# Will this change to a Trainium2 kernel pass its check?

The kernel runs 3 model parts in a row (tinyllama, hgrn, minicpm2) on the 8 cores of one Trainium2 chip. It is written with Tile and Bass and kept as a source tree under src/, which a build step joins into one file. The check builds it, runs it in the instruction-level simulator with the race detector on, and compares the outputs with a reference. The source before the change passes.

## The change

~~~diff
--- a/src/common/stream.py
+++ b/src/common/stream.py
@@ -1,7 +1,7 @@
 from src.common.order import Mark
 class Load:
-    def __init__(self, name, shape, pieces, calm=False):
-        self.name, self.shape, self.pieces, self.calm = name, shape, pieces, calm
+    def __init__(self, name, shape, pieces, calm=False, aside=()):
+        self.name, self.shape, self.pieces, self.calm, self.aside, self.aside_mark = name, shape, pieces, calm, aside, None
         self.after, self.freed, self.mark, self.tile = [], None, None, None
     def bytes(self):
         n = 2
@@ -58,6 +58,14 @@
             else:
                 self.sent += 1
                 x.mark = self._send(x, x.pieces, self.sems[self.sent % self.SEMS])
+    def send_aside(self, engine, *names):
+        sem, count = self.cx.tc.alloc_semaphore("aside"), 0
+        for x in (self.loads[n] for n in names):
+            assert not x.after and x.aside_mark is None, x.name
+            for part, source in x.aside:
+                engine.dma_start(out=part(x.tile), in_=source).then_inc(sem, 16)
+                count += 16
+            x.aside_mark = Mark(sem, count)
     def _send(self, x, pieces, sem):
         sp, count = self.cx.nc.sync, self.counts.get(sem.name, 0)
         if count:
@@ -73,8 +81,8 @@
     def get(self, name):
         self.advance()
         x = self.loads[name]
-        assert x.mark is not None, f"{name} has not been sent for"
-        return x.tile, x.mark
+        assert x.mark is not None and (x.aside_mark or not x.aside), f"{name} has not been sent for"
+        return x.tile, [x.mark, x.aside_mark] if x.aside else x.mark
     def free(self, name, *marks):
         self.loads[name].freed = marks
         self.advance()
--- a/src/schedule.py
+++ b/src/schedule.py
@@ -41,6 +41,7 @@
     run(entries[0])
     t_weights.rotary(cx, t.p, slice(1, 3))
     cx.consts.load_own()
+    cx.stream.send_aside(cx.nc.scalar, "w_gate", "w_up")
     cx.exchange.open()
     t.own.load()
     t_weights.own_columns(cx, t.p)
@@ -73,10 +74,12 @@
     keep_warm(cx, 2, "wo")
     step(attends[1])
     t.own.turn()
-    step(x1s[0], attends[2])
-    run(x1s[0], attends[1], outputs[1])
+    run(x1s[0])
+    step(attends[2])
+    run(attends[1], outputs[1])
     step(attends[2], attends[2])
     run(attends[2], outputs[2])
+    keep_warm(cx, 10, "w_gate")
     t_in.join_columns(cx, t)
     weave(ins[0], x1s[1], pause(3), x1s[2])
     t.vectors.load(t.vectors.cleared)
@@ -101,9 +104,9 @@
     gates, h.x1s = ([f(cx, h, i) for i in three] for f in (h_gates.gates, h_output.finish))
     part = cx.exchange.ends("part")
     weave(gates[0], pause(4), t.ends[2])
+    t_out.send_rows(cx, t)
     h.msg_free, h.flow_free = cx.exchange.ends("y0"), [t.y0[2]]
     weave(gates[1], pause(4), h_output.output(cx, h, 0, 0, *part))
-    t_out.send_rows(cx, t)
     weave(gates[2], pause(2), h.x1s[0])
     run(h_output.output(cx, h, 1, 1, *part))
 def recurrence_feed_forward(cx, h):
--- a/src/tinyllama/ffn_in.py
+++ b/src/tinyllama/ffn_in.py
@@ -12,9 +12,9 @@
     if b == 2 * WHOLE:
         half, _ = cx.stream.get("gu_half")
         return (lambda k: half[:, k, :]), s.half
-    w, here = cx.stream.get(("w_gate", "w_up")[b % 2])
-    c = 128 * (b // 2)
-    return (lambda k: w[:, k, c : c + 128]), here
+    up, c = (b // 4, b % 4) if b < 8 else (b - 8, 4)
+    w, here = cx.stream.get(("w_gate", "w_up")[up])
+    return (lambda k: w[:, k, 128 * c : 128 * c + 128]), here
 def ffn_in(cx, s, i):
     nc, p = cx.nc, s.p
     x, arrived = p.x1all[i], s.x1all[i]
@@ -25,7 +25,7 @@
     marks = {}
     for b in range(2 * WHOLE + 1):
         block, here = _block(cx, s, b)
-        (bank, free), at = ((g, u)[b % 2], b // 2) if b < 8 else (rest, b - 8)
+        (bank, free), at = ((g, u)[b // 4], b % 4) if b < 8 else (rest, b - 8)
         waits = [*free, here, arrived]
         marks[b] = cx.pe.tick(chain(cx, bank.f[:, T * at : T * at + T], [(block(k), x_tiles[k]) for k in range(16)], {0: waits}))
         if b == 4:
--- a/src/tinyllama/weights.py
+++ b/src/tinyllama/weights.py
@@ -8,7 +8,7 @@
     x = [Load(f"x{i}", [128, D], [(lambda t: t[:], ins["x"][T * i : T * i + T, :])]) for i in range(TILES)]
     view = lambda n: ins[n].rearrange("(p j) n -> p (j n)", j=STEP)
     qkv = [Load(n, [128, 16, w], [(lambda t: t[:].rearrange("p j n -> p (j n)"), view(n))]) for n, w in (("w_q", QUERY), ("w_k", KEYS), ("w_v", KEYS))]
-    gu = [Load(n, [128, 16, FF], _rows_of_x1(ins[n])) for n in ("w_gate", "w_up")]
+    gu = [Load(n, [128, 16, FF], *(lambda low, high: (low, False, high))(*_rows_of_x1(ins[n]))) for n in ("w_gate", "w_up")]
     down = ins["w_down"][0 : 128 * WHOLE, :].rearrange("(k p) n -> p k n", p=128)
     wd = [Load(f"wd{j}", [128, 2, D], cut([(lambda t: t[:], down[:, 2 * j : 2 * j + 2, :])], 1), calm=True) for j in range(2)]
     wd.append(Load("wd2", [128, 2, D], [(lambda t: t[:, 0, :], down[:, 4, :]), (lambda t: t[0:HALF, 1, :], ins["w_down"][128 * WHOLE : FF, :])], calm=True))
@@ -23,10 +23,11 @@
         *wd,
     ]
 def _rows_of_x1(w):
-    out = [(lambda t: t[:].rearrange("p (c h) n -> p c h n", h=2)[:, :, 0], w[0:NEXT_D, :].rearrange("(c r) n -> r c n", r=NEXT)[0:128])]
+    out = [], []
     for c in range(8):
+        out[0].append((lambda t, c=c: t[:, 2 * c], w[NEXT * c : NEXT * c + 128, :]))
         for h, row in enumerate((NEXT * c + 128, NEXT_D + REST * c)):
-            out.append((lambda t, c=c, h=h: t[64 * h : 64 * h + 64, 2 * c + 1], w[row : row + REST, :]))
+            out[h].append((lambda t, c=c, h=h: t[64 * h : 64 * h + 64, 2 * c + 1], w[row : row + REST, :]))
     return out
 def gain_pieces(ins):
     return [(0, slice(0, D), ins["g_a"][:])]
~~~

## Review

The diff sends part of w_gate and w_up from a second engine with a new semaphore named "aside", and get then returns a list of two marks. The file of the first hunk is src/common/stream.py. How are the tiles of the loads placed, and who hands out the semaphores?

~~~text
$ cat -n src/common/stream.py | sed -n '1,80p'
1	from src.common.order import Mark
2	class Load:
3	    def __init__(self, name, shape, pieces, calm=False):
4	        self.name, self.shape, self.pieces, self.calm = name, shape, pieces, calm
5	        self.after, self.freed, self.mark, self.tile = [], None, None, None
6	    def bytes(self):
7	        n = 2
8	        for x in self.shape[1:]:
9	            n *= x
10	        return -(-n // 32) * 32
11	class Pad:
12	    def __init__(self, size):
13	        self.size = size
14	class Gate:
15	    def __init__(self, mark):
16	        self.mark = mark
17	class Stream:
18	    SEMS = 14
19	    def __init__(self, cx, loads):
20	        self.cx, self.queue = cx, [x for x in loads if not isinstance(x, Pad)]
21	        self.loads = {x.name: x for x in loads if isinstance(x, Load)}
22	        self.sems = [cx.tc.alloc_semaphore(f"stream{k}") for k in range(self.SEMS)]
23	        self.calm_sems = [cx.tc.alloc_semaphore(f"calm{k}") for k in range(2)]
24	        self.counts, self.sent = {}, 0
25	        size = cx.arena.end["ring"] - cx.arena.start["ring"]
26	        head, live = 0, []
27	        for x in loads:
28	            if isinstance(x, Pad):
29	                head += x.size
30	            if not isinstance(x, Load):
31	                continue
32	            if head + x.bytes() > size:
33	                head = 0
34	            lo, hi = head, head + x.bytes()
35	            x.after = [y for a, b, y in live if a < hi and lo < b]
36	            left = [(a, min(b, lo), y) for a, b, y in live if a < lo] + [(max(a, hi), b, y) for a, b, y in live if b > hi]
37	            live = left + [(lo, hi, x)]
38	            x.tile = cx.arena.tile("ring", x.name, x.shape, at=lo)
39	            head = hi
40	    def advance(self):
41	        cx, nc = self.cx, self.cx.nc
42	        while self.queue and self._may_go(self.queue[0]):
43	            x = self.queue.pop(0)
44	            if isinstance(x, Gate):
45	                cx.hold(nc.sync, x.mark())
46	                continue
47	            if callable(x):
48	                x()
49	                continue
50	            if not x.pieces:
51	                x.mark = [m for y in x.after for m in y.freed]
52	                continue
53	            for y in x.after:
54	                cx.hold(nc.sync, *y.freed)
55	            if x.calm:
56	                for n, piece in enumerate(x.pieces):
57	                    x.mark = [x.mark[-1] if n else None, self._send(x, [piece], self.calm_sems[n % 2])]
58	            else:
59	                self.sent += 1
60	                x.mark = self._send(x, x.pieces, self.sems[self.sent % self.SEMS])
61	    def _send(self, x, pieces, sem):
62	        sp, count = self.cx.nc.sync, self.counts.get(sem.name, 0)
63	        if count:
64	            self.cx.hold(sp, Mark(sem, count))
65	        for part, source in pieces:
66	            source = source(sp) if callable(source) else source
67	            sp.dma_start(out=part(x.tile), in_=source).then_inc(sem, 16)
68	            count += 16
69	        self.counts[sem.name] = count
70	        return Mark(sem, count)
71	    def _may_go(self, x):
72	        return x.mark() is not None if isinstance(x, Gate) else callable(x) or all(y.freed is not None for y in x.after)
73	    def get(self, name):
74	        self.advance()
75	        x = self.loads[name]
76	        assert x.mark is not None, f"{name} has not been sent for"
77	        return x.tile, x.mark
78	    def free(self, name, *marks):
79	        self.loads[name].freed = marks
80	        self.advance()
~~~

Line 35 places each load's predecessors in x.after, line 38 places the tile in the ring, and lines 54 to 60 hold nc.sync before sending; line 77 returns x.mark. The lines do not show who allocates the semaphores behind tc.alloc_semaphore. From line 1, the import of Mark: what does order.py make of a list of marks inside a list of waits?

~~~text
$ cat -n src/common/order.py | sed -n '1,70p'
1	from collections import namedtuple
2	Mark = namedtuple("Mark", "sem value section", defaults=(None,))
3	class Progress:
4	    def __init__(self, cx, name):
5	        self.cx, self.sem, self.count = cx, cx.tc.alloc_semaphore(name), 0
6	    def tick(self, inst):
7	        inst.then_inc(self.sem, 1)
8	        self.count += 1
9	        return self.now()
10	    def now(self):
11	        return Mark(self.sem, self.count, self.cx.section) if self.count else None
12	class Holds:
13	    def __init__(self, cx):
14	        self.cx, self.passed = cx, {}
15	    def __call__(self, engine, *marks):
16	        for m in marks:
17	            if isinstance(m, list):
18	                self(engine, *m)
19	                continue
20	            if m is None or m.section not in (None, self.cx.section):
21	                continue
22	            key = engine.engine, m.sem.name, m.section
23	            if self.passed.get(key, 0) < m.value:
24	                engine.wait_ge(m.sem, m.value)
25	                self.passed[key] = m.value
26	def run(*stages):
27	    for s in stages:
28	        for _ in s:
29	            pass
30	def step(*stages):
31	    for s in stages:
32	        next(s, None)
33	def pause(gaps):
34	    for _ in range(gaps):
35	        yield
36	def at_gap(stage, *args):
37	    stage(*args)
38	    yield
39	def weave(main, *others):
40	    left = list(others)
41	    for _ in main:
42	        while left:
43	            if next(left[0], left) is left:
44	                left.pop(0)
45	                continue
46	            break
47	    run(*left)
~~~

Lines 16 to 19 flatten nested lists, and lines 22 to 25 keep a passed value per engine, semaphore name and section. In the diff, w_gate gets value 128 and w_up 256 on one semaphore (8 pieces of 16 each), so a wait at 128 may be reachable by w_up increments. Who else takes w_gate, w_up, the name aside or semaphores, and who calls get and keep_warm?

~~~text
$ grep -rnE 'w_gate|w_up|aside|alloc_semaphore|stream\.get|keep_warm|gu_half|\.scalar\b.*dma|"ring"|Progress\(' src
src/minicpm2/warm.py:4:    w, here = cx.stream.get("wqkv3")
src/minicpm2/output.py:7:    w, here = cx.stream.get("wo3")
src/minicpm2/values.py:6:    v, here = cx.stream.get("v3")
src/minicpm2/project.py:11:    w, here = cx.stream.get("wqkv3")
src/minicpm2/weights.py:18:        calm("wgu3", [128, 12, 2 * FF], paired(ins["w_gate"], 0, FF, OWN) + paired(ins["w_up"], FF, FF, OWN), 2),
src/minicpm2/weights.py:25:    sem = cx.tc.alloc_semaphore("minicpm2_rotary")
src/minicpm2/ffn.py:10:    w, here = cx.stream.get("wgu3")
src/minicpm2/ffn.py:31:    w, here = cx.stream.get("wd3")
src/minicpm2/cache.py:8:    k, here = cx.stream.get("k3")
src/minicpm2/scores.py:8:    k, _ = cx.stream.get("k3")
src/schedule.py:47:    x, here = cx.stream.get("x0")
src/schedule.py:53:    keep_warm(cx, 9)
src/schedule.py:55:    keep_warm(cx, 3)
src/schedule.py:58:    keep_warm(cx, 2)
src/schedule.py:65:    keep_warm(cx, 3)
src/schedule.py:71:    keep_warm(cx, 7, "wo")
src/schedule.py:73:    keep_warm(cx, 2, "wo")
src/schedule.py:94:def keep_warm(cx, count, name="w_q"):
src/schedule.py:95:    w, here = cx.stream.get(name)
src/common/arena.py:4:    "ring": 121600,
src/common/stream.py:22:        self.sems = [cx.tc.alloc_semaphore(f"stream{k}") for k in range(self.SEMS)]
src/common/stream.py:23:        self.calm_sems = [cx.tc.alloc_semaphore(f"calm{k}") for k in range(2)]
src/common/stream.py:25:        size = cx.arena.end["ring"] - cx.arena.start["ring"]
src/common/stream.py:38:            x.tile = cx.arena.tile("ring", x.name, x.shape, at=lo)
src/common/order.py:5:        self.cx, self.sem, self.count = cx, cx.tc.alloc_semaphore(name), 0
src/common/consts.py:14:        nc, sem = self.cx.nc, self.cx.tc.alloc_semaphore(dst.name.split("/")[-1] + "_in")
src/common/consts.py:16:        nc.scalar.dma_start(out=dst[:], in_=src[:, :]).then_inc(sem, 16)
src/common/vectors.py:12:        sem = self.cx.tc.alloc_semaphore(self.name + "_in")
src/common/exchange.py:17:        arrived, done = (cx.tc.alloc_semaphore(f"{name}_{end}") for end in ("in", "out"))
src/common/exchange.py:25:        arrived, done = (cx.tc.alloc_semaphore(f"{name}_{end}") for end in ("in", "out"))
src/common/context.py:11:        self.pe, self.act, self.dve, self.pool = self.counters = [Progress(self, n) for n in ("pe", "act", "dve", "pool")]
src/tinyllama/ffn_out.py:8:    w = [cx.stream.get(f"wd{j}") for j in range(3)]
src/tinyllama/output.py:8:    w, here = cx.stream.get("wo")
src/tinyllama/project.py:11:        w, here = cx.stream.get(n)
src/tinyllama/weights.py:11:    gu = [Load(n, [128, 16, FF], _rows_of_x1(ins[n])) for n in ("w_gate", "w_up")]
src/tinyllama/weights.py:22:        Load("gu_half", [128, 16, 2 * HALF], []),
src/tinyllama/weights.py:41:    pool, sem = cx.nc.gpsimd, cx.tc.alloc_semaphore("xown_in")
src/tinyllama/weights.py:47:    ins, sem = cx.inputs("tinyllama"), cx.tc.alloc_semaphore(f"rotary{tiles.start}_in")
src/tinyllama/weights.py:50:        cx.nc.scalar.dma_start(out=p.cs[:, tiles, j, :], in_=src).then_inc(sem, 16)
src/tinyllama/ffn_in.py:6:    half, room = cx.stream.get("gu_half")
(56 lines in all)
~~~

The wait at 128 turns on whether DMAs issued by one engine complete in order. Which pages speak of the completion order of DMAs on one queue, and of semaphore races?

~~~text
$ grep -rnE '(in order|out of order|complet|FIFO|ordering).*(queue|DMA|dma)|(queue|DMA|dma).*(in order|out of order|FIFO|ordering|complet)|semaphore race|[Ss]em.*race' docs
(library or docs, not printed)
~~~

src/ has w_gate and w_up loaded only through weights.py:11 among the tinyllama lines, and keep_warm takes a name at schedule.py:94. In docs/, trainium-docs/engines/05-dma-engines.md:131 and 152 treat queue order and shared counts, and 152 warns of two DMAs in flight on one semaphore. From the hunks of schedule.py: what stands between send_aside and the first get of w_gate, and does anything wait for 256 first?

~~~text
$ cat -n src/schedule.py | sed -n '28,107p'
28	        with cx.critical("decode_last"):
29	            m_ffn.ffn_out(cx, m)
30	            cx.exchange.finish()
31	            arrived(cx, [m.p.y2all], [m.y2all])
32	        cx.nc.sync.dma_start(out=outs[2][:, :], in_=flat(m.p.y2all))
33	def prompt(cx, t, h, m):
34	    three = range(3)
35	    projects, attends, outputs, x1s, ins, outs, t.ends = ([f(cx, t, i) for i in three] for f in (t_project.project, t_attend.attend, t_output.output, t_output.finish, t_in.ffn_in, t_out.ffn_out, t_out.finish))
36	    entries = [t_entry.entry(cx, t, i) for i in three]
37	    cx.stream.advance()
38	    t.vectors.clear()
39	    cx.consts.identity(t.gains.load, lambda: t_weights.rotary(cx, t.p, slice(0, 1)), cx.consts.load_mask)
40	    t.gains.turn()
41	    run(entries[0])
42	    t_weights.rotary(cx, t.p, slice(1, 3))
43	    cx.consts.load_own()
44	    cx.exchange.open()
45	    t.own.load()
46	    t_weights.own_columns(cx, t.p)
47	    x, here = cx.stream.get("x0")
48	    warm(cx, 8, x[:, 0:512], here)
49	    cx.stream.free("x0", *t.x_read[0], cx.pe.now())
50	    t_weights.shape_rotary(cx, t.p, slice(0, 1))
51	    step(projects[0], projects[0])
52	    cx.consts.shape_mask()
53	    keep_warm(cx, 9)
54	    run(projects[0])
55	    keep_warm(cx, 3)
56	    step(attends[0], entries[1], entries[1], attends[0])
57	    t_weights.shape_rotary(cx, t.p, slice(1, 3))
58	    keep_warm(cx, 2)
59	    step(projects[1], attends[0])
60	    run(entries[1])
61	    cx.stream.free("x1", *t.x_read[1])
62	    step(projects[1])
63	    run(attends[0])
64	    step(entries[2])
65	    keep_warm(cx, 3)
66	    run(outputs[0], projects[1])
67	    step(entries[2], projects[2], attends[1])
68	    run(entries[2])
69	    cx.stream.free("x2", *t.x_read[2])
70	    step(projects[2], attends[1])
71	    keep_warm(cx, 7, "wo")
72	    run(projects[2])
73	    keep_warm(cx, 2, "wo")
74	    step(attends[1])
75	    t.own.turn()
76	    step(x1s[0], attends[2])
77	    run(x1s[0], attends[1], outputs[1])
78	    step(attends[2], attends[2])
79	    run(attends[2], outputs[2])
80	    t_in.join_columns(cx, t)
81	    weave(ins[0], x1s[1], pause(3), x1s[2])
82	    t.vectors.load(t.vectors.cleared)
83	    h_weights.bias(cx, h.p)
84	    m_weights.rotary(cx, m.p)
85	    run(ins[1])
86	    t.vectors.turn()
87	    h_weights.forget_bias(cx, h)
88	    m_weights.shape_rotary(cx, m.p)
89	    run(ins[2])
90	    run(outs[0])
91	    run(outs[1])
92	    weave(outs[2], pause(1), t.ends[0])
93	    run(t.ends[1])
94	def keep_warm(cx, count, name="w_q"):
95	    w, here = cx.stream.get(name)
96	    warm(cx, count, w[:].rearrange("p k n -> p (k n)")[:, 0:512], here)
97	def recurrence(cx, t, h):
98	    three = range(3)
99	    h.glu_done, h.trail_free = t.glu_done, [t.down[2]]
100	    h_gates.join_columns(cx, h)
101	    gates, h.x1s = ([f(cx, h, i) for i in three] for f in (h_gates.gates, h_output.finish))
102	    part = cx.exchange.ends("part")
103	    weave(gates[0], pause(4), t.ends[2])
104	    h.msg_free, h.flow_free = cx.exchange.ends("y0"), [t.y0[2]]
105	    weave(gates[1], pause(4), h_output.output(cx, h, 0, 0, *part))
106	    t_out.send_rows(cx, t)
107	    weave(gates[2], pause(2), h.x1s[0])
~~~

From the hunk of ffn_in.py: which marks do the blocks wait for in the new block order, how is the list from get used, and does any reader after b == 4 rely on the old order of gate and up blocks?

~~~text
$ cat -n src/tinyllama/ffn_in.py | sed -n '1,70p'
1	from src.common.glu import glu_columns
2	from src.common.norm import gathered_root, row
3	from src.common.pipes import chain
4	from src.tinyllama.config import D, FF, HALF, T, WHOLE
5	def join_columns(cx, s):
6	    half, room = cx.stream.get("gu_half")
7	    for j, n in enumerate(("w_gate", "w_up")):
8	        w, here = cx.stream.get(n)
9	        cx.hold_pool(here, *room)
10	        s.half = cx.pool.tick(cx.nc.gpsimd.tensor_copy(half[:, :, HALF * j : HALF * j + HALF], w[:, :, 128 * WHOLE : FF]))
11	def _block(cx, s, b):
12	    if b == 2 * WHOLE:
13	        half, _ = cx.stream.get("gu_half")
14	        return (lambda k: half[:, k, :]), s.half
15	    w, here = cx.stream.get(("w_gate", "w_up")[b % 2])
16	    c = 128 * (b // 2)
17	    return (lambda k: w[:, k, c : c + 128]), here
18	def ffn_in(cx, s, i):
19	    nc, p = cx.nc, s.p
20	    x, arrived = p.x1all[i], s.x1all[i]
21	    cols = p.cols[:, 9 + 3 * (i % 2) : 12 + 3 * (i % 2)]
22	    r = gathered_root(cx, cols, x[:], 8, D, 128, arrived)
23	    x_tiles = [x[:, k // 2, T * (k % 2) : T * (k % 2) + T] for k in range(16)]
24	    g, u, rest = (cx.arena.wide.take() for _ in range(3))
25	    marks = {}
26	    for b in range(2 * WHOLE + 1):
27	        block, here = _block(cx, s, b)
28	        (bank, free), at = ((g, u)[b % 2], b // 2) if b < 8 else (rest, b - 8)
29	        waits = [*free, here, arrived]
30	        marks[b] = cx.pe.tick(chain(cx, bank.f[:, T * at : T * at + T], [(block(k), x_tiles[k]) for k in range(16)], {0: waits}))
31	        if b == 4:
32	            line = row(cx, p.row[i][:], cols[:, 2:3], r)
33	        if b == 7:
34	            blocks = lambda v: v.rearrange("p (b t) -> p b t", t=T)
35	            read, s.glu_done = glu_columns(cx, p.glu, blocks(p.hid[i][:, 0:512]), blocks(g[0].f), blocks(u[0].f), p.row[i][:], 4, 128, marks[7], line, s.glu_done)
36	            cx.arena.wide.give(g[0], read)
37	            cx.arena.wide.give(u[0], read)
38	        if b < 2 * WHOLE:
39	            yield
40	    if i == 2:
41	        for load in ("w_gate", "w_up", "gu_half"):
42	            cx.stream.free(load, marks[2 * WHOLE])
43	    f, hid, one = rest[0].f, p.hid[i], lambda v: v.unsqueeze(1)
44	    glu_columns(cx, p.glu, one(hid[:, 512:640]), one(f[:, 0:128]), one(f[:, 128:256]), p.row[i][:], 1, 128, marks[10], line, s.glu_done)
45	    read, s.glu_done = glu_columns(cx, p.glu, one(hid[0:64, 640:768]), one(f[0:64, 256:384]), one(f[64:128, 256:384]), p.row[i][:], 1, 64, cx.dve.now())
46	    cx.arena.wide.give(rest[0], read)
47	    s.hid[i] = s.glu_done
~~~

From the hunk of weights.py: what stands before w_gate and w_up in the order of the ring, so that their bytes may be shared with an earlier load, and how did the pieces cover the tile before the change?

~~~text
$ cat -n src/tinyllama/weights.py | sed -n '1,60p'
1	from concourse import bass
2	from src.common.order import Mark
3	from src.common.rows import cut, plain
4	from src.common.stream import Load, Pad
5	from src.common.types import ALU
6	from src.tinyllama.config import D, FF, HALF, KEYS, NEXT, NEXT_D, OWN, QUERY, REST, STEP, T, TILES, WHOLE
7	def loads(cx, ins):
8	    x = [Load(f"x{i}", [128, D], [(lambda t: t[:], ins["x"][T * i : T * i + T, :])]) for i in range(TILES)]
9	    view = lambda n: ins[n].rearrange("(p j) n -> p (j n)", j=STEP)
10	    qkv = [Load(n, [128, 16, w], [(lambda t: t[:].rearrange("p j n -> p (j n)"), view(n))]) for n, w in (("w_q", QUERY), ("w_k", KEYS), ("w_v", KEYS))]
11	    gu = [Load(n, [128, 16, FF], _rows_of_x1(ins[n])) for n in ("w_gate", "w_up")]
12	    down = ins["w_down"][0 : 128 * WHOLE, :].rearrange("(k p) n -> p k n", p=128)
13	    wd = [Load(f"wd{j}", [128, 2, D], cut([(lambda t: t[:], down[:, 2 * j : 2 * j + 2, :])], 1), calm=True) for j in range(2)]
14	    wd.append(Load("wd2", [128, 2, D], [(lambda t: t[:, 0, :], down[:, 4, :]), (lambda t: t[0:HALF, 1, :], ins["w_down"][128 * WHOLE : FF, :])], calm=True))
15	    return [
16	        x[0],
17	        *qkv,
18	        *x[1:],
19	        Load("wo", [128, 2, D], plain(ins["w_o"])),
20	        Pad(5632),
21	        *gu,
22	        Load("gu_half", [128, 16, 2 * HALF], []),
23	        *wd,
24	    ]
25	def _rows_of_x1(w):
26	    out = [(lambda t: t[:].rearrange("p (c h) n -> p c h n", h=2)[:, :, 0], w[0:NEXT_D, :].rearrange("(c r) n -> r c n", r=NEXT)[0:128])]
27	    for c in range(8):
28	        for h, row in enumerate((NEXT * c + 128, NEXT_D + REST * c)):
29	            out.append((lambda t, c=c, h=h: t[64 * h : 64 * h + 64, 2 * c + 1], w[row : row + REST, :]))
30	    return out
31	def gain_pieces(ins):
32	    return [(0, slice(0, D), ins["g_a"][:])]
33	def own_pieces(cx, ins):
34	    g = ins["g_m"]
35	    return [
36	        (0, slice(0, 128), lambda e: g[bass.ds(cx.pid(e) * NEXT, 128)]),
37	        (1, slice(0, 64), lambda e: g[bass.ds(cx.pid(e) * NEXT + 128, 64)]),
38	        (1, slice(64, 128), lambda e: g[bass.ds(cx.pid(e) * REST + NEXT_D, 64)]),
39	    ]
40	def own_columns(cx, p):
41	    pool, sem = cx.nc.gpsimd, cx.tc.alloc_semaphore("xown_in")
42	    x, pid = cx.inputs("tinyllama")["x"].rearrange("(i p) n -> p i n", p=T), cx.pid(cx.nc.gpsimd)
43	    pool.dma_start(out=p.xown[:, :, 0:NEXT], in_=x[:, :, bass.ds(pid * NEXT, NEXT)]).then_inc(sem, 16)
44	    pool.dma_start(out=p.xown[:, :, NEXT:OWN], in_=x[:, :, bass.ds(pid * REST + NEXT_D, REST)]).then_inc(sem, 16)
45	    p.xown_in = Mark(sem, 32)
46	def rotary(cx, p, tiles):
47	    ins, sem = cx.inputs("tinyllama"), cx.tc.alloc_semaphore(f"rotary{tiles.start}_in")
48	    for j, n in enumerate(("cos", "sin")):
49	        src = ins[n].rearrange("(i p) e -> p i e", p=128)[:, tiles]
50	        cx.nc.scalar.dma_start(out=p.cs[:, tiles, j, :], in_=src).then_inc(sem, 16)
51	    p.cs_in[tiles.start] = Mark(sem, 32)
52	def shape_rotary(cx, p, tiles):
53	    dve = cx.nc.vector
54	    cx.hold(dve, p.cs_in[tiles.start])
55	    for h in range(2):
56	        half = slice(32 * h, 32 * h + 32)
57	        cx.dve.tick(dve.tensor_copy(p.cos[:, tiles, half], p.cs[:, tiles, 0, :]))
58	        end = cx.dve.tick(dve.tensor_scalar(p.sin[:, tiles, half], p.cs[:, tiles, 1, :], (-1.0, 1.0)[h], None, ALU.mult))
59	    p.ready.update({i: end for i in range(tiles.start, tiles.stop)})
~~~

The grep of docs/ pointed to 05-dma-engines.md:152 on one semaphore shared by two DMAs in flight. Where does the simulator in lib/concourse report a race on a semaphore?

~~~text
$ grep -rnE '[Ss]emaphore.{0,30}race|race.{0,40}[Ss]em|different increments|unordered inc|inc.{0,40}not ordered' lib/concourse
(library or docs, not printed)
~~~

The lib/ search pointed to bass_interp.py:2868, a replay by a race detector. schedule.py:42 to 80 shows no get of w_gate or w_up before the added keep_warm and join_columns; whether the engines behind those waits could first meet 256 is open. Which lines of lib/concourse name the detector and the order it gives to DMA increments and waits?

~~~text
$ grep -rnE 'race_detector|RaceDetector|detect_race|class .*Race|(ambiguous|non-monotonic|out.of.order).*(sem|inc)|sem.*(ambiguous|non-monotonic|out.of.order)' lib/concourse
(library or docs, not printed)
~~~

Open from the hunks are what warm and chain do with a list as the mark, and what send_rows and its neighbours read and write now that it comes before gates[1]. Which lines define and use them?

~~~text
$ grep -rnE 'def (warm|hold|hold_pool|chain|send_rows|ends|finish|send|open)\b|msg_free|flow_free|\.y0\b|"y0"|"part"|wait_ge|allow_race|race' src
src/states.py:28:    h.y0T, h.y0, h.trailed, h.done, h.gate_free = t.y0T, t.y0, [None, None], [None, None], [None, None]
src/schedule.py:102:    part = cx.exchange.ends("part")
src/schedule.py:104:    h.msg_free, h.flow_free = cx.exchange.ends("y0"), [t.y0[2]]
src/common/order.py:24:                engine.wait_ge(m.sem, m.value)
src/common/pipes.py:2:def warm(cx, count, rhs, *after):
src/common/pipes.py:8:def chain(cx, out, pairs, waits=None):
src/common/exchange.py:38:    def open(self):
src/common/exchange.py:42:    def ends(self, *kinds):
src/common/exchange.py:44:    def finish(self):
src/common/context.py:30:    def hold_pool(self, *marks):
src/tinyllama/ffn_out.py:18:def finish(cx, s, i):
src/tinyllama/ffn_out.py:21:    y = p.y0[i]
src/tinyllama/ffn_out.py:23:    s.y0[i] = end = cx.dve.tick(nc.vector.tensor_tensor(y[:], bank.f[:, 0:256], p.x1[:, i, :], ALU.add))
src/tinyllama/ffn_out.py:29:def send_rows(cx, s):
src/tinyllama/ffn_out.py:31:    for y, every in zip(s.p.y0, s.p.mixed):
src/tinyllama/ffn_out.py:34:    s.rows = [cx.exchange.to_first("rows", pairs, *s.y0.values())]
src/tinyllama/output.py:13:def finish(cx, s, i):
src/tinyllama/plan.py:25:    p.y0 = [tile("flow", f"y0_{i}", [128, 256]) for i in three]
src/hgrn/ffn_out.py:9:def finish(cx, s, i):
src/hgrn/ffn_out.py:15:def send_rows(cx, s, tiles, *after):
src/hgrn/output.py:13:def finish(cx, s, i):
src/hgrn/output.py:15:    cx.hold_pool(s.y0[i], p.b_o_in, *s.flow_free)
src/hgrn/output.py:16:    res = cx.pool.tick(nc.gpsimd.tensor_tensor(p.res[:, i, :], p.y0[i][:, 0:OWN], p.b_o[:], ALU.add))
src/hgrn/output.py:19:            cx.hold_pool(*s.msg_free)
src/hgrn/output.py:28:    cx.hold(nc.scalar, *s.msg_free)
src/hgrn/plan.py:5:    p = SimpleNamespace(junk=before.junk, glu=before.glu, row=before.row, y0=before.y0)
~~~

The lib/ search showed a SemaphoreRace class at race_detector.pyi:42 but not the rule it applies; the src/ search showed send_rows at ffn_out.py:29 handing y0 marks to exchange.to_first, with ends at exchange.py:42. The bodies of warm and chain in pipes.py stay unread. How do to_first and ends make their semaphores and waits, so that the moved send could change msg_free?

~~~text
$ cat -n src/common/exchange.py | sed -n '1,60p'
1	from functools import reduce
2	from operator import and_
3	from concourse.replica_groups import get_cc_xor_peer_info
4	from src.common.order import Mark
5	from src.common.types import F32, I32
6	NODE = 128
7	class Exchange:
8	    ARRIVALS = 16
9	    def __init__(self, cx):
10	        self.cx, self.sent = cx, []
11	    def gather(self, name, every, mine, *after):
12	        return self._send(name, every, mine, after, repeat="R p f -> S p R f")
13	    def scatter(self, name, every, mine, *after):
14	        return self._send(name, every, mine, after, rearrange="R p (S f) -> S p R f")
15	    def _send(self, name, every, mine, after, **pattern):
16	        cx, pool = self.cx, self.cx.nc.gpsimd
17	        arrived, done = (cx.tc.alloc_semaphore(f"{name}_{end}") for end in ("in", "out"))
18	        cx.hold(pool, *after)
19	        pool.remote_dma_broadcast_einops(every.bitcast(I32), mine.bitcast(I32), remote_sem=arrived, local_sem=done, **pattern)
20	        end = Mark(done, pool.remote_dma_broadcast_local_sem_inc)
21	        self.sent.append((name, end))
22	        return Mark(arrived, self.ARRIVALS)
23	    def to_first(self, name, tiles, *after):
24	        cx, pool = self.cx, self.cx.nc.gpsimd
25	        arrived, done = (cx.tc.alloc_semaphore(f"{name}_{end}") for end in ("in", "out"))
26	        cx.hold(pool, *after)
27	        for arm in pool.switch_core_id(n=NODE):
28	            routes = [get_cc_xor_peer_info(arm.logical - arm.logical % 8 + r, r) for r in range(8)]
29	            mask = reduce(and_, (x.peer_dma_mask for x in routes))
30	            each, mine = len(tiles) * mask.bit_count(), routes[arm.logical % 8]
31	            for every, own in tiles:
32	                lo, n = arm.logical % 8 * own.shape[1], own.shape[1]
33	                pool.remote_dma(every[:, lo : lo + n], own, remote_sem=arrived, local_sem=done, pid=mine.peer_pid, routing_id=mine.peer_routing_id, dma_engine_mask=mask)
34	            if arm.logical % 8:
35	                pool.sem_inc(arrived, 8 * each)
36	        self.sent.append((name, Mark(done, each)))
37	        return Mark(arrived, 8 * each)
38	    def open(self):
39	        cx, t = self.cx, self.cx.consts.minus_half
40	        every = cx.arena.tile("const", "hello", [128, 8, 1], F32)
41	        self.opened = self.gather("hello", every[:], t[:], cx.consts.half_ready)
42	    def ends(self, *kinds):
43	        return [end for name, end in self.sent if name.startswith(kinds)]
44	    def finish(self):
45	        self.cx.hold(self.cx.nc.gpsimd, self.opened, *self.ends(""))
~~~

The docs search pointed to 05-dma-engines.md:131 on the queue of the issuing engine and 152 on two DMAs in flight that share a semaphore. With w_gate at 128 and w_up at 256 on one queue, what do these lines say a wait for 128 proves?

~~~text
$ cat -n docs/trainium-docs/engines/05-dma-engines.md | sed -n '129,155p'
(library or docs, not printed)
~~~

exchange.py:17 to 43 give each send own semaphores, and ends picks y0 by name, so rows does not enter msg_free. 05-dma-engines.md:152 says that increments of a second DMA in flight can satisfy the wait for the first. Open are the bodies of warm, chain and the wide banks, the effect of the moved steps, and the detector's rule. Does the check report the shared semaphore?

## Verdict

1. The change splits w_gate and w_up: rows of h=1 go by 8 DMAs each from nc.scalar on one semaphore, aside. The marks are 8 x 16 = 128 for w_gate and 256 for w_up.
2. Before, stream.py:60 gave each load with pieces that is not calm, w_gate and w_up among them, the next of 14 semaphores, and stream.py:63 to 64 held nc.sync on the old count before a semaphore was reused. send_aside has no such hold, so all 16 DMAs may be in flight.
3. order.py:17 to 25 flattens the list and emits wait_ge(aside, 128). The added keep_warm on w_gate and the hold_pool at ffn_in.py:9 take that mark; join_columns gets w_gate before w_up. Schedule.py:42 to 80 shows no get of w_up before them.
4. By 05-dma-engines.md:152, early engine completions of w_up can fill the count while w_gate rows are missing. The wait at 128 can be met by different increments.
5. Ring bytes: the added assert requires an empty x.after, so no earlier load shares them in the ring.
6. Block order: b//4 and b%4 fill four gate and four up blocks before glu at b=7 (ffn_in.py:33 to 35); blocks 8 to 10 keep their places.
7. send_rows still follows t.ends[2]; exchange.py:43 picks y0 by name, so msg_free is unchanged.
8. Open: bodies of warm, chain and wide banks, the reordered attends[2], and the detector's rule. These weigh less. The shared count likely ends as a semaphore race.

Forecast: semaphore race.

## The check

~~~text
tile_stack_tinyllama_hgrn_minicpm2.py: 46 modules, 1622 lines
E   concourse.bass_interp.WorkerRaceCondition: Worker process crashed during simulation: 1 (exit code 1), 2 (exit code 1), 3 (exit code 1), 4 (exit code 1), 5 (exit code 1), 6 (exit code 1), 7 (exit code 1), 8 (exit code 1)
E   Worker 1 raised bass_rust.SemaphoreRace: PE (I-1034) waits for semaphore $127 aside >= 128, which can be met by Activation (I-344) (incremented it to 16), Activation (I-345) (incremented it to 32), Activation (I-346) (incremented it to 48), Activation (I-347) (incremented it to 64), Activation (I-348) (incremented it to 80), Activation (I-349) (incremented it to 96), Activation (I-350) (incremented it to 112), Activation (I-351) (incremented it to 128) and also by Activation (I-352) (incremented it to 144), Activation (I-353) (incremented it to 160), Activation (I-354) (incremented it to 176), Activation (I-355) (incremented it to 192), Activation (I-356) (incremented it to 208), Activation (I-357) (incremented it to 224), Activation (I-358) (incremented it to 240), Activation (I-359) (incremented it to 256): on hardware the wait may pass after either.
E   (The other workers' errors are in this exception's `raised`, and on stderr.)
1 failed
~~~

## Finding the cause

The check answered with a SemaphoreRace on aside: PE waits for 128, which increments of Activation up to 256 can also meet. How exactly do the lines of the changed send_aside in src/common/stream.py allocate the semaphore and carry the count from w_gate to w_up?

~~~text
$ cat -n src/common/stream.py | sed -n '59,90p'
59	                self.sent += 1
60	                x.mark = self._send(x, x.pieces, self.sems[self.sent % self.SEMS])
61	    def send_aside(self, engine, *names):
62	        sem, count = self.cx.tc.alloc_semaphore("aside"), 0
63	        for x in (self.loads[n] for n in names):
64	            assert not x.after and x.aside_mark is None, x.name
65	            for part, source in x.aside:
66	                engine.dma_start(out=part(x.tile), in_=source).then_inc(sem, 16)
67	                count += 16
68	            x.aside_mark = Mark(sem, count)
69	    def _send(self, x, pieces, sem):
70	        sp, count = self.cx.nc.sync, self.counts.get(sem.name, 0)
71	        if count:
72	            self.cx.hold(sp, Mark(sem, count))
73	        for part, source in pieces:
74	            source = source(sp) if callable(source) else source
75	            sp.dma_start(out=part(x.tile), in_=source).then_inc(sem, 16)
76	            count += 16
77	        self.counts[sem.name] = count
78	        return Mark(sem, count)
79	    def _may_go(self, x):
80	        return x.mark() is not None if isinstance(x, Gate) else callable(x) or all(y.freed is not None for y in x.after)
81	    def get(self, name):
82	        self.advance()
83	        x = self.loads[name]
84	        assert x.mark is not None and (x.aside_mark or not x.aside), f"{name} has not been sent for"
85	        return x.tile, [x.mark, x.aside_mark] if x.aside else x.mark
86	    def free(self, name, *marks):
87	        self.loads[name].freed = marks
88	        self.advance()
~~~

The planned fix gives each load a semaphore of its own, and Holds in order.py:22 keys on the semaphore name, so the two get different names. Which lines of the library define alloc_semaphore and its limit?

~~~text
$ grep -rnE 'def alloc_semaphore|out of semaphores|no free semaphore|NUM_SEMAPHORES|spare_sem' lib/concourse
(library or docs, not printed)
~~~

The message names PE (I-1034), likely the warm matmuls of the added keep_warm. How does warm in src/common/pipes.py attach the mark, and does chain treat it alike?

~~~text
$ cat -n src/common/pipes.py | sed -n '1,30p'
1	from src.common.types import ACT
2	def warm(cx, count, rhs, *after):
3	    bank, free = cx.arena.wide.take()
4	    cx.hold(cx.nc.tensor, *free, *after)
5	    for _ in range(count):
6	        inst = cx.nc.tensor.matmul(bank.f[:, 0 : rhs.shape[-1]], cx.consts.eye[:], rhs, start=True, stop=True)
7	    cx.arena.wide.give(bank, cx.pe.tick(inst))
8	def chain(cx, out, pairs, waits=None):
9	    pe, last = cx.nc.tensor, len(pairs) - 1
10	    for k, (lhsT, rhs) in enumerate(pairs):
11	        if waits and k in waits:
12	            cx.hold(pe, *waits[k])
13	        inst = pe.matmul(out, lhsT, rhs, start=k == 0, stop=k == last)
14	    return inst
15	def blocks_in_turn(cx, blocks, tiles, cut, waits, then):
16	    pe = cx.nc.tensor
17	    for last, ks in ((False, range(cut)), (True, range(cut, len(tiles)))):
18	        cx.hold(pe, *(then if last else ()))
19	        for (out, first, w), hold in zip(blocks, waits):
20	            cx.hold(pe, *(() if last else hold))
21	            for k in ks:
22	                inst = pe.matmul(out, w(k), tiles[k], start=first and k == 0, stop=k == len(tiles) - 1, skip_group_check=True)
23	            yield cx.pe.tick(inst) if last else None
24	def turn(cx, blocks, *after):
25	    pe, bank = cx.nc.tensor, cx.arena.small.take()
26	    bank, free = bank
27	    cx.hold(pe, *free, cx.consts.ready, *after)
28	    for out, in_ in blocks:
29	        k = in_.shape[0]
30	        lo = in_.base_partition()
~~~

pipes.py:4 and 12 pass marks on to cx.hold, so warm and chain take the list alike. stream.py:62 allocates one semaphore before the loop and 67 carries the count on. The library search showed where alloc_semaphore is declared and an error text in bacc.py, but no limit. Does the kernel pass once each load has its own semaphore and its own count?

The message names PE (I-1034) waiting for aside >= 128, met by Activation I-344 to I-351 (16 to 128) and also by I-352 to I-359 (144 to 256). stream.py:62, added by the change, allocates one semaphore for both loads; line 67 counts on, so w_gate is marked 128 (8 x 16) and w_up 256. Line 66 issues all 16 DMAs with no wait between the loads. The get of w_gate in keep_warm(cx, 10, "w_gate") hands both marks through stream.py:85 to warm, whose hold at pipes.py:4 likely is the wait named. Completions of w_up can fill 128 while rows of w_gate are missing. The patch gives each load its own semaphore, with a name of its own because order.py:22 keys passed waits by name.

~~~diff
--- a/src/common/stream.py
+++ b/src/common/stream.py
@@ -59,8 +59,8 @@
                 self.sent += 1
                 x.mark = self._send(x, x.pieces, self.sems[self.sent % self.SEMS])
     def send_aside(self, engine, *names):
-        sem, count = self.cx.tc.alloc_semaphore("aside"), 0
         for x in (self.loads[n] for n in names):
+            sem, count = self.cx.tc.alloc_semaphore(f"{x.name}_aside"), 0
             assert not x.after and x.aside_mark is None, x.name
             for part, source in x.aside:
                 engine.dma_start(out=part(x.tile), in_=source).then_inc(sem, 16)
~~~

The semaphore race should go away, since each of the two semaphores reaches 128 through the pieces of its own load alone. The kernel likely passes; the limit on semaphores and the moved steps of schedule.py are the parts that no line read so far has settled.

~~~text
tile_stack_tinyllama_hgrn_minicpm2.py: 46 modules, 1622 lines
Relative error of output 0 in the simulator: 4.345e-03
Relative error of output 1 in the simulator: 6.047e-03
Relative error of output 2 in the simulator: 5.979e-03
1 passed
~~~

The fix was run again with one part left out at a time (lines of the changed kernel):
- src/common/stream.py:62: not needed, the check passes without it.
- src/common/stream.py:64: needed, the last part left.

What is left of the fix, which passes:

~~~diff
--- a/src/common/stream.py
+++ b/src/common/stream.py
@@ -61,6 +61,7 @@
     def send_aside(self, engine, *names):
         sem, count = self.cx.tc.alloc_semaphore("aside"), 0
         for x in (self.loads[n] for n in names):
+            sem, count = self.cx.tc.alloc_semaphore(f"{x.name}_aside"), 0
             assert not x.after and x.aside_mark is None, x.name
             for part, source in x.aside:
                 engine.dma_start(out=part(x.tile), in_=source).then_inc(sem, 16)
~~~

## Why

In src/common/stream.py, send_aside put the DMAs of w_gate and w_up on one semaphore, aside, with no wait between the two loads. Eight DMAs of 16 each marked w_gate at 128, and eight more marked w_up at 256. The first run ended in a SemaphoreRace: PE waits for aside >= 128, which Activation I-344 to I-351 can meet and I-352 to I-359 can also meet. With a semaphore allocated inside the loop for each load, the check passed, also with the old allocation left before the loop.

In these runs, a wait for the first load's count failed where a second load's DMAs followed on the same semaphore with no wait between; what held was a separate semaphore for each load's aside part, or, in _send, a hold on the old count before reuse.

Read before the verdict: src/common/stream.py:1-80, src/common/order.py:1-70, src/schedule.py:28-107, src/tinyllama/ffn_in.py:1-70, src/tinyllama/weights.py:1-60, src/common/exchange.py:1-60, docs/trainium-docs/engines/05-dma-engines.md:129-155.
